# Will this change to a Trainium2 kernel pass its check?

The kernel runs 4 model parts in a row (aimv2, gmlpb, mamba370, rnnt) on the 8 cores of one Trainium2 chip. It is written with Tile and Bass and kept as a source tree under src/, which a build step joins into one file. The check builds it, runs it in the instruction-level simulator with the race detector on, and compares the outputs with a reference. The source before the change passes.

## The change

~~~diff
--- a/src/aimv2/dense.py
+++ b/src/aimv2/dense.py
@@ -60,7 +60,7 @@
         for _ in range(2):
             turned = turn.copy(nc.vector, k.dve)
         k.stream.issue("mwo01")
-        last = warm(k, k.bank[4], 8)
+        last = warm(k, k.bank[4], 18)
         finished(k, ["wposT", "bank0", "bank1"], turned, (k.pe, last))
         finished(k, "bank2", (k.act, done[2]), (k.pe, last))
 
--- a/src/aimv2/project.py
+++ b/src/aimv2/project.py
@@ -1,6 +1,7 @@
 from src.common.dims import ABC, ACT, ALU, D, F32
 from src.common.flips import flip, flip_out
 from src.common.norms import rstd
+from src.common.section import finished
 def project(k):
     nc, pe, dve = k.nc, k.pe, k.dve
     x0, x1 = k["x1_0"], k["x1_1"]
@@ -47,6 +48,7 @@
     act.hold(nc.vector, ready)
     c = dve(nc.vector.scalar_tensor_tensor(h1[:], x1[:], st[:, 5:6], k["gm_1"][:], ALU.mult, ALU.mult))
     dve.hold(nc.tensor, c)
+    finished(k, ["xo_0", "xo_1", "gm_0", "gm_1"], (dve, c))
     view, c = flip(k, k.bank[0], h1[:], 128, 4)
     pe.hold(nc.vector, c)
     for n in range(2):
--- a/src/common/exchange.py
+++ b/src/common/exchange.py
@@ -1,11 +1,9 @@
 def send(k, *moves):
     with k.tc.collective(replica_groups=[list(range(8))], shared_outs=[m[0] for m in moves], sems=len(moves)) as cc:
-        counts = []
         for sem, (out, src, pattern) in zip(cc.sems, moves):
             pattern, *sizes = pattern.split(";")
             how = "rearrange" if "S" in pattern.split("->")[0] else "repeat"
             sizes = {name: int(n) for name, n in (s.split("=") for s in sizes)}
-            counts.append(cc.remote_dma_broadcast_einops(out, src, remote_sem=sem, sizes=sizes or None, **{how: pattern}))
-        for sem, count, (out, _, _) in zip(cc.sems, counts, moves):
+            count = cc.remote_dma_broadcast_einops(out, src, remote_sem=sem, sizes=sizes or None, **{how: pattern})
             cc.wait_inc(sem, count, acquire=[out])
 
--- a/src/common/kit.py
+++ b/src/common/kit.py
@@ -17,10 +17,11 @@
         self.arena = Arena(tc.nc)
         self.bank = Banks(self)
         self.plan = {n: p for plan in plans for n, p in plan.items()}
-        self.kept, self.used, self.loose = {}, None, set()
+        self.kept, self.used = {}, None
         self.pe, self.act, self.dve, self.pool = self.engine_lanes = [Lane(tc, n) for n in ("pe", "act", "dve", "pool")]
         self.io = [Lane(tc, f"io{i}") for i in range(11)]
         self.lanes = [*self.engine_lanes, *self.io]
+        self.loose = set(self.io)
     def place(self, name, offset, shape, dtype=BF16):
         t = self.kept[name] = self.arena.place(name, offset, shape, dtype)
         if self.used is not None:
--- a/src/common/outputs.py
+++ b/src/common/outputs.py
@@ -1,25 +1,29 @@
 from src.common import exchange
 from src.common.dims import A, AB, ABC, BF16, CORES, D, SEQ
+def on_first(k):
+    return k.tc.If(k.nc.sync.partition_id() == 0)
 def gather(k, *sources):
     out = [k.nc.dram_tensor(name, [CORES, *t.shape], BF16) for name, t in sources]
     exchange.send(k, *[(g[:], t, "R p f -> S R p f") for g, (_, t) in zip(out, sources)])
     return out
 def store(k, out, g, rows):
     start = k.nc.sync.dma_start
-    start(out=out[0:480, :].rearrange("(i c j) f -> c i (j f)", c=CORES, j=SEQ), in_=g[:, 0:A, :].rearrange("c (i j) f -> c i (j f)", j=SEQ))
-    if rows >= AB:
+    with on_first(k):
+        start(out=out[0:480, :].rearrange("(i c j) f -> c i (j f)", c=CORES, j=SEQ), in_=g[:, 0:A, :].rearrange("c (i j) f -> c i (j f)", j=SEQ))
         start(out=out[480:512, :].rearrange("(c r) f -> c r f", c=8), in_=g[:, A:AB, :])
-    if rows >= ABC:
-        start(out=out[512:768, :].rearrange("(c r) f -> c r f", c=8), in_=g[:, AB:ABC, :])
+        if rows == ABC:
+            start(out=out[512:768, :].rearrange("(c r) f -> c r f", c=8), in_=g[:, AB:ABC, :])
 def gather_halves(k, y3):
     out = [k.nc.dram_tensor(f"y3_{h}", [CORES, 32, 512], BF16) for h in range(2)]
     exchange.send(k, *[(g[:], y3[:, h, :], "R (j t) f -> S R t (j f);j=4") for h, g in enumerate(out)])
     return out
 def store_halves(k, out, halves):
-    for h, g in enumerate(halves):
-        rows = out[240 * h:240 * h + 240, :].rearrange("(i c j) f -> c i (j f)", c=CORES, j=SEQ)
-        k.nc.sync.dma_start(out=rows, in_=g[:, 0:30, :].rearrange("c (i j) f -> c i (j f)", j=SEQ))
+    with on_first(k):
+        for h, g in enumerate(halves):
+            rows = out[240 * h:240 * h + 240, :].rearrange("(i c j) f -> c i (j f)", c=CORES, j=SEQ)
+            k.nc.sync.dma_start(out=rows, in_=g[:, 0:30, :].rearrange("c (i j) f -> c i (j f)", j=SEQ))
 def store_last(k, out, g):
-    for n in range(2):
-        k.nc.sync.dma_start(out=out[768:1280, 512 * n:512 * n + 512].rearrange("(c r) f -> c r f", c=8), in_=g[:, D * n:D * n + D, :])
+    with on_first(k):
+        for n in range(2):
+            k.nc.sync.dma_start(out=out[768:1280, 512 * n:512 * n + 512].rearrange("(c r) f -> c r f", c=8), in_=g[:, D * n:D * n + D, :])
 
--- a/src/gmlpb/dense_out.py
+++ b/src/gmlpb/dense_out.py
@@ -21,7 +21,8 @@
         pe.hold(nc.vector, c)
         c = dve(nc.vector.tensor_tensor(y[:], k.bank[5][0:ABC, :], k["y0_0"][:, 0:512], ALU.add))
         finished(k, "y1", (dve, c))
+        warm(k, k.bank[4], 8)
         finished(k, "send4", (dve, norm_in(k, c, k.bank[6])))
-        warm(k, k.bank[4], 8)
+        warm(k, k.bank[4], 18)
         tap_diagonals(k)
 
--- a/src/gmlpb/spatial.py
+++ b/src/gmlpb/spatial.py
@@ -21,5 +21,5 @@
         finished(k, "send3", copied[2], copied[3])
         for b in range(4):
             finished(k, f"bank{b}", (pe, pe.n), copied[b])
-        warm(k, k.bank[4], 8)
+        warm(k, k.bank[4], 12)
 
--- a/src/mamba370/link.py
+++ b/src/mamba370/link.py
@@ -22,7 +22,8 @@
     return dve(nc.vector.tensor_tensor(k["vd"][:].rearrange("p r h e -> p (r h) e"), ps.rearrange("p (g e) -> p g e", e=64), dt, ALU.mult))
 def links(k, ready, banks):
     nc, pe, dve, act = k.nc, k.pe, k.dve, k.act
-    dve.hold(nc.tensor, ready)
+    for lane, c in ready:
+        lane.hold(nc.tensor, c)
     places = ((banks[0], 0), (banks[1], 0), (banks[2], 0), (banks[1], 384))
     counts = {}
     for a in (0, 2, 1, 3):
@@ -32,9 +33,11 @@
     for a in (0, 2, 1, 3):
         bank, at = places[a]
         pe.hold(nc.vector, counts[3] if a == 1 else counts[a])
-        if a < 3:
-            lo, n = BEHIND[a]
-            dve(nc.vector.tensor_copy(k["gto"][:, lo:lo + n], bank[:, at + 128:at + 128 + n]))
         last = dve(nc.vector.tensor_tensor(k["gtd"][:, a, :], bank[:, at:at + 128], k["causal"][:], ALU.mult))
-    return last
+    dve.hold(nc.scalar, last)
+    for a in range(3):
+        bank, at = places[a]
+        lo, n = BEHIND[a]
+        copied = act(nc.scalar.copy(k["gto"][:, lo:lo + n], bank[:, at + 128:at + 128 + n]))
+    return last, copied
 
--- a/src/mamba370/mix.py
+++ b/src/mamba370/mix.py
@@ -2,9 +2,9 @@
 from src.common.lanes import Ring
 from src.mamba370.config import BEHIND, HEAD
 class Mix:
-    def __init__(self, k, banks, acc):
-        self.k, self.ring, self.acc = k, Ring(banks), acc
-        self.scaled, self.read, self.exp, self.freed, self.out = {}, {}, {}, 0, {}
+    def __init__(self, k, banks, columns):
+        self.k, self.ring, self.columns = k, Ring(banks), columns
+        self.scaled, self.read, self.exp, self.joined = {}, {}, {}, {}
     def spread(self, h, ready):
         k, nc = self.k, self.k.nc
         bank = self.ring.take(nc.tensor)
@@ -12,45 +12,49 @@
         c = k.pe(nc.tensor.matmul(bank[:], k["identf"][0:4, h:h + 1].to_broadcast([4, 128]), k["run"][:], start=True, stop=True))
         self.scaled[h] = (bank, c)
     def fade(self, h):
-        k, nc, rc = self.k, self.k.nc, self.k["runc"]
+        k, nc, rc, i = self.k, self.k.nc, self.k["runc"], h % 2
         bank, c = self.scaled[h]
         k.pe.hold(nc.vector, c)
+        k.dve.hold(nc.vector, self.columns)
+        k.dve.hold(nc.scalar, self.columns)
         if h:
             k.act.hold(nc.vector, self.exp[h - 1][0])
         for a in range(4):
             last = nc.vector.tensor_scalar(k["dg"][:, a, :], bank[:, 128 * a:128 * a + 128], rc[:, a, h:h + 1], 0.0, ALU.add, ALU.min)
         n = k.dve(last)
         k.pe.hold(nc.scalar, c)
-        k.dve.hold(nc.scalar, n)
-        diag = k.act(nc.scalar.activation(k["fdd"][:], k["dg"][:], ACT.Exp))
+        k.dve.hold(nc.scalar, max(n, self.joined.get(h - 2, 0)))
+        diag = k.act(nc.scalar.activation(k[f"fdd{i}"][:], k["dg"][:], ACT.Exp))
         for a, (lo, cols) in enumerate(BEHIND):
-            last = nc.scalar.activation(k["fdo"][:, lo:lo + cols], bank[:, 128 * a + 128:512], ACT.Exp, bias=rc[:, a, h:h + 1])
+            last = nc.scalar.activation(k[f"fdo{i}"][:, lo:lo + cols], bank[:, 128 * a + 128:512], ACT.Exp, bias=rc[:, a, h:h + 1])
         self.exp[h] = (diag, k.act(last))
         self.ring.give((k.act, self.exp[h][1]))
-        i = h % 2
-        k.act.hold(nc.vector, diag)
+    def join(self, h):
+        k, nc, i = self.k, self.k.nc, h % 2
+        k.act.hold(nc.vector, self.exp[h][1])
         if h > 1:
             k.pe.hold(nc.vector, self.read[h - 2])
-        k.dve(nc.vector.tensor_tensor(k[f"ltd{i}"][:], k["fdd"][:], k["gtd"][:], ALU.mult))
-        k.act.hold(nc.vector, self.exp[h][1])
-        self.freed = k.dve(nc.vector.tensor_tensor(k[f"lto{i}"][:], k["fdo"][:], k["gto"][:], ALU.mult))
+        k.dve(nc.vector.tensor_tensor(k[f"ltd{i}"][:], k[f"fdd{i}"][:], k["gtd"][:], ALU.mult))
+        self.joined[h] = k.dve(nc.vector.tensor_tensor(k[f"lto{i}"][:], k[f"fdo{i}"][:], k["gto"][:], ALU.mult))
     def product(self, h, ready):
         k, nc, i = self.k, self.k.nc, h % 2
         out = self.acc[h // 2][HEAD * i:HEAD * i + HEAD, :]
-        k.dve.hold(nc.tensor, max(self.freed, ready))
+        k.dve.hold(nc.tensor, max(self.joined[h], ready))
         for a in range(4):
             last = nc.tensor.matmul(out[:, 128 * a:128 * a + 128], k["vd"][:, a, h, :], k[f"ltd{i}"][:, a, :], start=a == 0, stop=False, skip_group_check=True)
             if a < 3:
                 lo, cols = BEHIND[a]
                 last = nc.tensor.matmul(out[:, 128 * a + 128:512], k["vd"][:, a, h, :], k[f"lto{i}"][:, lo:lo + cols], start=False, stop=a == 2, skip_group_check=True)
         self.read[h] = k.pe(last)
-    def finish(self, f):
+    def finish(self, f, engine, lane):
         k, nc, mix, send, zs = self.k, self.k.nc, self.k["mix"], self.k["send5"], self.k["zs"]
         k.pe.hold(nc.vector, self.read[2 * f + 1])
-        k.dve(nc.vector.scalar_tensor_tensor(mix[:], k["u"][:, f, :], k["skip"][:, f:f + 1], self.acc[f][:], ALU.mult, ALU.add))
-        k.dve.hold(nc.vector)
+        if f:
+            k.pool.hold(nc.vector)
+        c = k.dve(nc.vector.scalar_tensor_tensor(mix[:], k["u"][:, f, :], k["skip"][:, f:f + 1], self.acc[f][:], ALU.mult, ALU.add))
+        k.dve.hold(engine, c)
         view = lambda t: t.rearrange("p (i c j) -> p c i j", i=STEPS, c=CORES)
-        k.dve(nc.vector.tensor_tensor(send[:, :, f, 0:A].rearrange("p c (i j) -> p c i j", i=STEPS), view(mix[:, 0:480]), view(zs[:, f, 0:480]), ALU.mult))
+        lane(engine.tensor_tensor(send[:, :, f, 0:A].rearrange("p c (i j) -> p c i j", i=STEPS), view(mix[:, 0:480]), view(zs[:, f, 0:480]), ALU.mult))
         view = lambda t: t.rearrange("p (c j) -> p c j", c=CORES)
-        return k.dve(nc.vector.tensor_tensor(send[:, :, f, A:AB], view(mix[:, 480:512]), view(zs[:, f, 480:512]), ALU.mult))
+        return lane(engine.tensor_tensor(send[:, :, f, A:AB], view(mix[:, 480:512]), view(zs[:, f, 480:512]), ALU.mult))
 
--- a/src/mamba370/plan.py
+++ b/src/mamba370/plan.py
@@ -24,8 +24,10 @@
     "vd": (W + 52096, [128, 4, 4, 64], BF16),
     "gtd": (W + 54144, [128, 4, 128], BF16),
     "gto": (W + 55168, [128, 768], BF16),
-    "fdd": (W + 56704, [128, 4, 128], BF16),
-    "fdo": (W + 57728, [128, 768], BF16),
+    "fdd0": (W + 56704, [128, 4, 128], BF16),
+    "fdo0": (W + 57728, [128, 768], BF16),
+    "fdo1": (W + 16896, [128, 768], BF16),
+    "fdd1": (W + 18432, [128, 4, 128], BF16),
     "dg": (W + 59264, [128, 4, 128], F32),
     **{f"ltd{i}": (W + 61312 + 1024 * i, [128, 4, 128], BF16) for i in range(2)},
     **{f"lto{i}": (W + (63360 if i == 0 else 8192), [128, 768], BF16) for i in range(2)},
--- a/src/mamba370/sequence.py
+++ b/src/mamba370/sequence.py
@@ -1,5 +1,4 @@
-from src.aimv2.down import down_first, down_rest
-from src.common.feed import Feed
+from src.common.feed import warm
 from src.common.section import finished, section
 from src.mamba370 import link
 from src.mamba370.mix import Mix
@@ -13,41 +12,45 @@
             lane.hold(nc.tensor, c)
         ran = steps(k, p, k.bank[0])
         k.pe.hold(nc.sync)
-        k.stream.issue("rwo")
+        k.stream.issue("mwo10")
         nc.scalar.preload_act_table_set(EXP)
         p.tile(2, nc.scalar, k.act)
         p.tile(3, nc.vector, k.dve)
         p.tile(0, nc.scalar, k.act)
         p.conv(2)
-        cols = link.columns(k, ran, k.bank[0])
         p.tile(1, nc.scalar, k.act)
         p.conv(3)
-        mix = Mix(k, k.bank[5:7], None)
+        mix = Mix(k, k.bank[5:7], link.columns(k, ran, k.bank[0]))
         mix.spread(0, ran)
+        mix.fade(0)
         p.conv(0)
+        got, copied = link.links(k, [(k.dve, max(p.u[3], mix.columns)), *p.evac.values()], [k.bank[1], k.bank[2], k.bank[0]])
         p.conv(1)
-        got = link.links(k, p.u[3], [k.bank[1], k.bank[2], k.bank[0]])
+        mix.spread(1, ran)
+        mix.fade(1)
         vd = link.values(k, p.u[1], k.bank[7])
+        mix.join(0)
         mix.acc = k.bank[3:5]
+        k.dve.hold(nc.tensor, got)
+        k.act.hold(nc.tensor, copied)
+        p.gate(0, k.bank[1])
         k.dve.hold(nc.tensor, p.u[1])
-        mix.fade(0)
-        mix.spread(1, ran)
-        k.dve.hold(nc.tensor, got)
-        p.gate(0, k.bank[1])
+        mix.product(0, vd)
+        mix.spread(2, ran)
+        mix.join(1)
         p.gate(1, k.bank[2])
         k.stream.release("wf", k.pe, k.pe.n)
-        feed = Feed(down_first(k, 1, k.bank[7], 2), down_rest(k, k.bank[0]))
-        k.dve.hold(nc.tensor)
-        feed.take(3)
-        for h in range(4):
-            mix.product(h, vd)
-            feed.take(4)
-            if h < 3:
-                mix.fade(h + 1)
-                if h < 2:
-                    mix.spread(h + 2, ran)
-            if h % 2:
-                end = mix.finish(h // 2)
-        finished(k, "send5", (k.dve, end))
-        feed.drain()
+        mix.fade(2)
+        mix.product(1, vd)
+        mix.spread(3, ran)
+        first = mix.finish(0, nc.gpsimd, k.pool)
+        mix.join(2)
+        mix.fade(3)
+        mix.product(2, vd)
+        mix.join(3)
+        mix.product(3, vd)
+        end = mix.finish(1, nc.vector, k.dve)
+        finished(k, "send5", (k.dve, end), (k.pool, first))
+        k.stream.issue("mwo11")
+        warm(k, k.bank[0], 14)
 
--- a/src/rnnt/last.py
+++ b/src/rnnt/last.py
@@ -1,4 +1,5 @@
-from src.common.dims import SIGMOID, LN_EXP
+from src.aimv2.down import down_first, down_rest
+from src.common.dims import LN_EXP, SIGMOID
 from src.common.feed import Feed
 from src.common.section import finished, section
 from src.mamba370 import own
@@ -10,7 +11,6 @@
     nc = k.nc
     with section(k, "last"):
         rows = biases(k, k.io[2])
-        k.stream.issue("rdn1")
         padded = k.pool(nc.gpsimd.memset(k["trC"][:], 0.0))
         nc.scalar.preload_act_table_set(LN_EXP)
         gained, squared = own.gains_out(k)
@@ -20,13 +20,17 @@
         nc.scalar.preload_act_table_set(SIGMOID)
         first.drain()
         ready = k.dve.n
+        k.stream.issue("mwo11")
         k.io[2].hold(nc.tensor, rows)
         ready = drive(k, ready)
         k.io[2].hold(nc.vector, rows)
         k.pool.hold(nc.vector, padded)
-        rest = Feed(own.w_out(k, 1, gained, lambda: None, k.bank[1]))
+        k.stream.issue("rup0")
+        k.stream.issue("rdn0")
+        rest = Feed(own.w_out(k, 1, gained, lambda: None, k.bank[1]), down_first(k, 1, k.bank[7], 2), down_rest(k, k.bank[0]))
         end = loop(k, ready, rest)
         rest.drain()
+        k.stream.issue("rdn1")
         nc.scalar.preload_act_table_set(LN_EXP)
         end = mlp(k, end)
         finished(k, "y3", (k.dve, end))
--- a/src/rnnt/loop.py
+++ b/src/rnnt/loop.py
@@ -41,7 +41,7 @@
             act(nc.scalar.activation((rg if bank is a else zg)[:], bank[:, 128:256] if bank is a else bank[:, 0:128], ACT.Sigmoid))
         if i + 1 < STEPS:
             drive_part(k, i + 1)
-        feed.take()
+        feed.take(3)
         act.hold(nc.vector, act.n - 1)
         dve(nc.vector.tensor_tensor(rn[:], rg[:], a[:, 0:128], ALU.mult))
         dve.hold(nc.vector)
--- a/src/rnnt/plan.py
+++ b/src/rnnt/plan.py
@@ -3,22 +3,22 @@
 from src.rnnt.config import DIM, GATES
 PLAN = {
     "rrow": (W + 16896, [1, GATES], BF16),
-    "rxT": (W, [128, 4, A], BF16),
-    "drive": (W + 512, [A, 3, DIM], BF16),
-    "trT": (W + 3584, [128, STEPS + 1, 128], BF16),
-    "state0": (W + 28672, [128, 128], F32),
-    "state1": (W + 29184, [128, 128], F32),
-    "hb": (W + 29696, [128, 128], BF16),
-    **{n: (W + 29952 + 512 * i, [128, 128], F32) for i, n in enumerate(("rg", "zg", "ng", "rn", "rn2", "zh", "omz", "nt"))},
-    "trC": (W + 34048, [128, 4, 64], BF16),
+    "rxT": (W + 41760, [128, 4, A], BF16),
+    "drive": (W + 42272, [A, 3, DIM], BF16),
+    "trT": (W + 45344, [128, STEPS + 1, 128], BF16),
+    "state0": (W + 48160, [128, 128], F32),
+    "state1": (W + 48672, [128, 128], F32),
+    "hb": (W + 49184, [128, 128], BF16),
+    **{n: (W + 49440 + 512 * i, [128, 128], F32) for i, n in enumerate(("rg", "zg", "ng", "rn", "rn2", "zh", "omz", "nt"))},
+    "trC": (W + 53536, [128, 4, 64], BF16),
     "bo": (W + 19968, [128, 128], BF16),
     "bmd": (W + 20224, [128, 128], BF16),
-    "x3": (W + 34560, [128, 2, 128], F32),
-    "rhn": (W + 35584, [128, 2, 128], BF16),
-    "rhT": (W + 36096, [128, 4, 64], BF16),
-    "rtmp": (W + 36608, [128, 4, 64], F32),
-    "rhid": (W + 37632, [128, 16, 64], BF16),
-    "y3": (W + 39680, [128, 2, 128], BF16),
-    "rstats": (W + 40192, [128, 24], F32),
+    "x3": (W + 54048, [128, 2, 128], F32),
+    "rhn": (W + 55072, [128, 2, 128], BF16),
+    "rhT": (W + 55584, [128, 4, 64], BF16),
+    "rtmp": (W + 56096, [128, 4, 64], F32),
+    "rhid": (W + 57120, [128, 16, 64], BF16),
+    "y3": (W + 59168, [128, 2, 128], BF16),
+    "rstats": (W + 59680, [128, 24], F32),
 }
 
--- a/src/schedule.py
+++ b/src/schedule.py
@@ -12,7 +12,7 @@
 from src.rnnt.last import last
 from src.rnnt import loads as rnnt_loads
 LOADS = [*gmlpb_loads.POSITION, *aimv2_loads.FIRST, *mamba_loads.W_IN, *aimv2_loads.DOWN[0], *gmlpb_loads.W_IN, *gmlpb_loads.W_OUT,
-         *aimv2_loads.DOWN[1], *mamba_loads.W_OUT[0], *rnnt_loads.GATES, *rnnt_loads.DENSE[:2], *mamba_loads.W_OUT[1], *rnnt_loads.DENSE[2:]]
+         *aimv2_loads.DOWN[1], *mamba_loads.W_OUT[0], *rnnt_loads.GATES, *mamba_loads.W_OUT[1], *rnnt_loads.DENSE]
 SLOT = [*range(14), 0,
         1, 2, 3,
         4, 5, 6,
@@ -20,7 +20,8 @@
         12, 13, 0,
         1, 2,
         7, 8, 9, 10,
-        11, 3, 4, 5, 6, 12, 13]
+        11, 3,
+        7, 8, 1, 2, 11]
 def run(k):
     outs = k.outs
     consts.build(k)
@@ -35,14 +36,15 @@
     exchange.send(k, (k["recv3"][:], k["send3"][:], "R f S q t -> S f R q t"))
     dense_out(k)
     exchange.send(k, (k["recv4"][:], k["send4"][:], "R p q l -> S p R q l"))
+    y1, = outputs.gather(k, ("y1_all", k["y1"][:]))
     sequence(k)
     exchange.send(k, (k["recv5"][:], k["send5"][:], "R p S f l -> S p R f l"))
     last(k)
-    first, rest, y1 = outputs.gather(k, ("y0_first", k["y0_0"][:]), ("y0_rest", k["y0_1"][:]), ("y1_all", k["y1"][:]))
-    outputs.store(k, outs[0], first, ABC)
-    outputs.store_last(k, outs[0], rest)
     outputs.store(k, outs[1], y1, ABC)
     y2, = outputs.gather(k, ("y2_all", k["y2"][:]))
     outputs.store(k, outs[2], y2, AB)
+    first, rest = outputs.gather(k, ("y0_first", k["y0_0"][:]), ("y0_rest", k["y0_1"][:]))
+    outputs.store(k, outs[0], first, ABC)
+    outputs.store_last(k, outs[0], rest)
     outputs.store_halves(k, outs[3], outputs.gather_halves(k, k["y3"]))
 
~~~

## Review

The diff moves link.columns to the constructor of Mix and makes fade wait on self.columns through dve holds. It also changes links to a list of pairs and evacuations. The first question, from the hunk on src/mamba370/link.py: what does columns return, which bank and tiles does it touch, and what do links and values wait for?

~~~text
$ cat -n src/mamba370/link.py | sed -n '1,42p'
1	from src.common.dims import ALU, BF16
2	from src.mamba370.config import BEHIND, T
3	def columns(k, ready, bank):
4	    nc, pe, dve = k.nc, k.pe, k.dve
5	    dve.hold(nc.tensor, ready)
6	    for r in range(4):
7	        for i, src in enumerate(("run", "dt")):
8	            last = nc.tensor.transpose(bank[:, 16 * i + 4 * r:16 * i + 4 * r + 4], k[src][:, 128 * r:128 * r + 128], k["identf"][0:4, 0:4])
9	    pe.hold(nc.vector, pe(last))
10	    dve(nc.vector.tensor_scalar(k["runc"][:], bank[:, 0:16].rearrange("p (r h) -> p r h", r=4), -1.0, None, ALU.mult))
11	    return dve(nc.vector.tensor_copy(k["dtc"][:], bank[:, 16:32].rearrange("p (r h) -> p r h", r=4)))
12	def values(k, ready, bank):
13	    nc, pe, dve = k.nc, k.pe, k.dve
14	    dve.hold(nc.tensor, ready)
15	    ps = bank[:].bitcast(BF16)
16	    for r in range(4):
17	        for f in range(2):
18	            last = nc.tensor.transpose(ps[:, 256 * r + 128 * f:256 * r + 128 * f + 128], k["u"][:, f, 128 * r:128 * r + 128], k["ident"][:])
19	    pe.hold(nc.vector, pe(last))
20	    dve.hold(nc.vector)
21	    dt = k["dtc"][:].rearrange("p r h -> p (r h)").unsqueeze(2).to_broadcast([128, 16, 64])
22	    return dve(nc.vector.tensor_tensor(k["vd"][:].rearrange("p r h e -> p (r h) e"), ps.rearrange("p (g e) -> p g e", e=64), dt, ALU.mult))
23	def links(k, ready, banks):
24	    nc, pe, dve, act = k.nc, k.pe, k.dve, k.act
25	    dve.hold(nc.tensor, ready)
26	    places = ((banks[0], 0), (banks[1], 0), (banks[2], 0), (banks[1], 384))
27	    counts = {}
28	    for a in (0, 2, 1, 3):
29	        bank, at = places[a]
30	        t0 = 128 * a
31	        counts[a] = pe(nc.tensor.matmul(bank[:, at:at + T - t0], k["u"][:, 2, t0:t0 + 128], k["u"][:, 3, t0:T], start=True, stop=True))
32	    for a in (0, 2, 1, 3):
33	        bank, at = places[a]
34	        pe.hold(nc.vector, counts[3] if a == 1 else counts[a])
35	        if a < 3:
36	            lo, n = BEHIND[a]
37	            dve(nc.vector.tensor_copy(k["gto"][:, lo:lo + n], bank[:, at + 128:at + 128 + n]))
38	        last = dve(nc.vector.tensor_tensor(k["gtd"][:, a, :], bank[:, at:at + 128], k["causal"][:], ALU.mult))
39	    return last
~~~

In src/mamba370/link.py columns ends on a DVE copy from its bank, and link.links formerly wrote gto on nc.vector at line 37. After the change gto is written by nc.scalar and read in Mix.join on nc.vector, where join waits for exp[h][1] and, for h > 1, also for PE's read[h-2]. Two hazards are named: gto read in join(0) before its copy, and Pool against DVE on mix. From the Ring import in the mix.py hunk: what do hold and Ring count?

~~~text
$ cat -n src/common/lanes.py | sed -n '1,60p'
1	class Lane:
2	    def __init__(self, tc, name):
3	        self.sem, self.n, self.seen = tc.alloc_semaphore(name), 0, {}
4	    def restart(self):
5	        self.n, self.seen = 0, {}
6	    def __call__(self, inst, by=1):
7	        inst.then_inc(self.sem, by)
8	        self.n += by
9	        return self.n
10	    def dma(self, inst):
11	        return self(inst, 16)
12	    def hold(self, engine, count=None):
13	        count = self.n if count is None else count
14	        if count > self.seen.get(engine.engine, 0):
15	            engine.wait_ge(self.sem, count)
16	            self.seen[engine.engine] = count
17	class Ring:
18	    def __init__(self, items):
19	        self.items, self.turn = list(items), -1
20	        self.credit = [None] * len(self.items)
21	    def restart(self):
22	        self.credit = [None] * len(self.items)
23	    def take(self, *engines):
24	        self.turn += 1
25	        credit = self.credit[self.turn % len(self.items)]
26	        for lane, count in credit or ():
27	            for engine in engines:
28	                lane.hold(engine, count)
29	        return self.items[self.turn % len(self.items)]
30	    def give(self, *credit, back=0):
31	        self.credit[(self.turn - back) % len(self.items)] = credit
~~~

The same diff hunk of src/mamba370/sequence.py places conv(0), conv(1), tile and gate around the links. Which file defines these, and which lines mention gto, fdd, fdo or evac?

~~~text
$ grep -rnE 'def (conv|tile|gate|steps|spread|warm|finished|section)\b|evac|"gto"|fdd|fdo|BEHIND' src
src/common/section.py:3:def section(k, name):
src/common/section.py:18:def finished(k, names, *at):
src/common/feed.py:20:def warm(k, bank, n, columns=512):
src/mamba370/mix.py:3:from src.mamba370.config import BEHIND, HEAD
src/mamba370/mix.py:8:    def spread(self, h, ready):
src/mamba370/mix.py:25:        diag = k.act(nc.scalar.activation(k["fdd"][:], k["dg"][:], ACT.Exp))
src/mamba370/mix.py:26:        for a, (lo, cols) in enumerate(BEHIND):
src/mamba370/mix.py:27:            last = nc.scalar.activation(k["fdo"][:, lo:lo + cols], bank[:, 128 * a + 128:512], ACT.Exp, bias=rc[:, a, h:h + 1])
src/mamba370/mix.py:34:        k.dve(nc.vector.tensor_tensor(k[f"ltd{i}"][:], k["fdd"][:], k["gtd"][:], ALU.mult))
src/mamba370/mix.py:36:        self.freed = k.dve(nc.vector.tensor_tensor(k[f"lto{i}"][:], k["fdo"][:], k["gto"][:], ALU.mult))
src/mamba370/mix.py:44:                lo, cols = BEHIND[a]
src/mamba370/link.py:2:from src.mamba370.config import BEHIND, T
src/mamba370/link.py:36:            lo, n = BEHIND[a]
src/mamba370/link.py:37:            dve(nc.vector.tensor_copy(k["gto"][:, lo:lo + n], bank[:, at + 128:at + 128 + n]))
src/mamba370/config.py:3:BEHIND = [(0, 384), (384, 256), (640, 128)]
src/mamba370/project.py:15:        self.k, self.ring, self.conv_ring, self.evac, self.turned = k, Ring(banks), Ring(conv_banks), {}, 0
src/mamba370/project.py:22:    def tile(self, f, engine, lane):
src/mamba370/project.py:29:        self.evac[f] = (lane, n)
src/mamba370/project.py:30:    def conv(self, f):
src/mamba370/project.py:32:        lane, n = self.evac[f]
src/mamba370/project.py:38:    def gate(self, f, bank):
src/mamba370/project.py:50:def steps(k, project, bank):
src/mamba370/plan.py:26:    "gto": (W + 55168, [128, 768], BF16),
src/mamba370/plan.py:27:    "fdd": (W + 56704, [128, 4, 128], BF16),
src/mamba370/plan.py:28:    "fdo": (W + 57728, [128, 768], BF16),
~~~

Lane.hold waits for the given count, skips counts already seen, and is one engine's wait only. Project in src/mamba370/project.py owns tile, conv, gate and evac. In the new sequence exp[0] is counted before links copies gto, so join(0) seems to wait for an older Act count. Does conv(1) or steps put a later Act wait on nc.vector, and which banks and tiles do they use?

~~~text
$ cat -n src/mamba370/project.py | sed -n '1,80p'
1	from src.common.dims import A, AB, ACT, ALU, CORES, STEPS
2	from src.common.lanes import Ring
3	from src.mamba370.config import DT, T, VAL, Z
4	def in_order(k):
5	    nc, recv, hT = k.nc, k["recv4"], k["mhT"]
6	    k.pool(nc.gpsimd.memset(k["pre"][:, :, 0:4], 0.0))
7	    ready = []
8	    for t, (engine, lane) in enumerate(((nc.vector, k.dve), (nc.scalar, k.act), (nc.vector, k.dve), (nc.gpsimd, k.pool))):
9	        copy = engine.copy if engine is nc.scalar else engine.tensor_copy
10	        ready.append((lane, lane(copy(hT[:, t, 0:480].rearrange("p (i c j) -> p i c j", i=STEPS, c=CORES), recv[:, :, t, 0:A].rearrange("p c (i j) -> p i c j", i=STEPS)))))
11	    ready.append((k.dve, k.dve(nc.vector.tensor_copy(hT[:, :, 480:512].rearrange("p k (c j) -> p k c j", c=CORES), recv[:, :, :, A:AB].rearrange("p c k j -> p k c j")))))
12	    return ready
13	class Project:
14	    def __init__(self, k, banks, conv_banks):
15	        self.k, self.ring, self.conv_ring, self.evac, self.turned = k, Ring(banks), Ring(conv_banks), {}, 0
16	        self.u, self.last = {}, {}
17	    def dense(self, bank, lo, m):
18	        k = self.k
19	        for kt in range(4):
20	            last = k.nc.tensor.matmul(bank[0:m, :], k["wf"][:, kt, lo:lo + m], k["mhT"][:, kt, :], start=kt == 0, stop=kt == 3)
21	        return k.pe(last)
22	    def tile(self, f, engine, lane):
23	        k, bank = self.k, self.ring.take(self.k.nc.tensor)
24	        c = self.dense(bank, VAL + 128 * f, 128)
25	        k.pe.hold(engine, c)
26	        copy = engine.copy if engine is k.nc.scalar else engine.tensor_copy
27	        n = lane(copy(k["pre"][:, f, 4:516], bank[:]))
28	        self.ring.give((lane, n))
29	        self.evac[f] = (lane, n)
30	    def conv(self, f):
31	        k, nc, bank = self.k, self.k.nc, self.conv_ring.take(self.k.nc.tensor)
32	        lane, n = self.evac[f]
33	        lane.hold(nc.tensor, n)
34	        for j in range(4):
35	            last = nc.tensor.matmul(bank[:], k["dtap"][:, 4 * f + j, :], k["pre"][:, f, 1 + j:513 + j], start=j == 0, stop=j == 3)
36	        self.u[f] = self.silu(k["u"][:, f, :], bank, k.pe(last))
37	        self.conv_ring.give((k.dve, self.u[f]))
38	    def gate(self, f, bank):
39	        c = self.dense(bank, Z + 128 * f, 128)
40	        return self.silu(self.k["zs"][:, f, :], bank, c)
41	    def silu(self, out, bank, ready):
42	        k, th = self.k, self.k[f"th{self.turned % 2}"]
43	        k.pe.hold(k.nc.scalar, ready)
44	        k.dve.hold(k.nc.scalar, self.last.get(self.turned % 2, 0))
45	        c = k.act(k.nc.scalar.activation(th[:], bank[:], ACT.Tanh))
46	        k.act.hold(k.nc.vector, c)
47	        self.last[self.turned % 2] = n = k.dve(k.nc.vector.scalar_tensor_tensor(out, th[:], 1.0, bank[:], ALU.add, ALU.mult))
48	        self.turned += 1
49	        return n
50	def steps(k, project, bank):
51	    nc, act, dve, pe = k.nc, k.act, k.dve, k.pe
52	    hf, xb, ab, dt, run = (k[n] for n in ("hf", "xb", "ab", "dt", "run"))
53	    pe.hold(nc.vector, project.dense(bank, DT, 4))
54	    c = dve(nc.vector.tensor_scalar(xb[:], bank[0:4, :], hf[:, 0:1], None, ALU.add))
55	    dve.hold(nc.scalar, c)
56	    act(nc.scalar.activation(ab[:], xb[:], ACT.Abs))
57	    act.hold(nc.scalar)
58	    act(nc.scalar.activation(ab[:], ab[:], ACT.Exp, scale=-1.0))
59	    act.hold(nc.scalar)
60	    c = act(nc.scalar.activation(ab[:], ab[:], ACT.Ln, bias=1.0))
61	    act.hold(nc.vector, c)
62	    dve(nc.vector.scalar_tensor_tensor(dt[:], xb[:], 0.0, ab[:], ALU.max, ALU.add))
63	    dve.hold(nc.vector)
64	    dve(nc.vector.tensor_scalar(xb[:], dt[:], hf[:, 1:2], -1.0, ALU.mult, ALU.mult))
65	    dve.hold(nc.vector)
66	    return dve(nc.vector.tensor_tensor_scan(run[:], k["ones"][0:4, 0:1].to_broadcast([4, T]), xb[:], 0.0, ALU.mult, ALU.add))
~~~

conv(1) waits on nc.vector for a Tanh count behind the gto copies in the same Act order, and join(0) follows, so the gto read is ordered; values adds a DVE self-wait covering gtd. Mix.finish waits for Pool before it rewrites mix. Open: memory of moved tiles, slots of the weight stream, loose lanes. From k.loose and section in the diff: what does the section boundary wait for and reset?

~~~text
$ cat -n src/common/section.py | sed -n '1,60p'
1	from contextlib import contextmanager
2	@contextmanager
3	def section(k, name):
4	    for lane in k.lanes:
5	        lane.restart()
6	    k.stream.restart()
7	    k.used, k.early, done = {}, {}, {}
8	    with k.tc.tile_critical(name=name, done=done):
9	        yield
10	        ends = [(lane, lane.n) for lane in k.lanes if lane.n and lane not in k.loose]
11	        for tensor_name, tensor in k.used.items():
12	            for lane, count in k.early.get(tensor_name, ends):
13	                done.setdefault((lane.sem, count), []).append(tensor[:])
14	        for lane in k.lanes:
15	            if lane.n:
16	                done.setdefault((lane.sem, lane.n), [])
17	    k.used = None
18	def finished(k, names, *at):
19	    for n in [names] if isinstance(names, str) else names:
20	        k.early[n] = at
~~~

section restarts the lanes, then lists lane ends for used tensors unless a name in k.early overrides them; lanes in k.loose are left out of ends, and the changed Kit puts all io lanes there. From the src/common/kit.py hunk: how are streams, loose lanes and used tensors kept, and what does __getitem__ place?

~~~text
$ cat -n src/common/kit.py | sed -n '1,60p'
1	from src.common.arena import Arena
2	from src.common.dims import BF16
3	from src.common.lanes import Lane
4	class Banks:
5	    def __init__(self, k):
6	        self.k = k
7	    def __getitem__(self, b):
8	        if isinstance(b, slice):
9	            return [self[i] for i in range(8)[b]]
10	        if self.k.used is not None:
11	            self.k.used[f"bank{b}"] = self.k.arena.bank[b]
12	        return self.k.arena.bank[b]
13	class Kit:
14	    def __init__(self, tc, ins, outs, plans):
15	        self.tc, self.nc = tc, tc.nc
16	        self.ins, self.outs = {n: t[:] for n, t in ins.items()}, [o[:] for o in outs]
17	        self.arena = Arena(tc.nc)
18	        self.bank = Banks(self)
19	        self.plan = {n: p for plan in plans for n, p in plan.items()}
20	        self.kept, self.used, self.loose = {}, None, set()
21	        self.pe, self.act, self.dve, self.pool = self.engine_lanes = [Lane(tc, n) for n in ("pe", "act", "dve", "pool")]
22	        self.io = [Lane(tc, f"io{i}") for i in range(11)]
23	        self.lanes = [*self.engine_lanes, *self.io]
24	    def place(self, name, offset, shape, dtype=BF16):
25	        t = self.kept[name] = self.arena.place(name, offset, shape, dtype)
26	        if self.used is not None:
27	            self.used[name] = t
28	        return t
29	    def __getitem__(self, name):
30	        if name not in self.kept:
31	            return self.place(name, *self.plan[name])
32	        if self.used is not None:
33	            self.used[name] = self.kept[name]
34	        return self.kept[name]
~~~

Kit fills loose with an empty set before the change, and used tensors are recorded by name in every section. With io lanes loose, a tensor loaded or read by DMA in a section is reported finished at engine counts alone, unless a finished call names other counts for it. Which lines of src use io lanes, loose, stream.issue or stream.release, and does any DMA end a section unwaited?

~~~text
$ grep -rnE 'io\[|\.io\b|io, |loose|\.dma\(|dma_start|stream\.|Feed\(|warm\(k' src
src/aimv2/down.py:6:        k.stream.ready(nc.tensor, f"down{n}{f // 8}")
src/aimv2/down.py:11:                k.stream.release(f"down{n}{j}", pe, c, last=False)
src/aimv2/down.py:22:            k.stream.ready(nc.tensor, f"down{n}{f // 8}")
src/aimv2/down.py:28:                    k.stream.release(f"down{n}{j}", pe, c)
src/aimv2/norm.py:17:        self.ready[i] = self.k.io[i % XT].n
src/aimv2/norm.py:22:            k.io[i % XT].hold(nc.vector, self.ready[i])
src/aimv2/norm.py:27:            k.io[i % XT].hold(nc.scalar, self.ready[i])
src/aimv2/norm.py:39:        k.io[i % XT].hold(nc.vector, self.ready[i])
src/aimv2/project.py:10:            k.stream.ready(nc.tensor, f"wo{h // 4}")
src/aimv2/project.py:20:        k.stream.release(f"wo{j}", pe, c)
src/aimv2/dense.py:15:        rows = constants(k, k.io[0])
src/aimv2/dense.py:18:        k.stream.issue("wpg")
src/aimv2/dense.py:19:        k.stream.take(nc.vector)
src/aimv2/dense.py:28:                k.stream.issue(ISSUE[g])
src/aimv2/dense.py:39:        warm(k, k.bank[0], 4)
src/aimv2/dense.py:44:        k.io[0].hold(nc.tensor, rows)
src/aimv2/dense.py:45:        k.io[0].hold(nc.vector, rows)
src/aimv2/dense.py:62:        k.stream.issue("mwo01")
src/aimv2/dense.py:63:        last = warm(k, k.bank[4], 8)
src/aimv2/attention.py:20:        ga, w = k.io[XT], k.io[XT + 1:]
src/aimv2/attention.py:21:        ga.dma(nc.sync.dma_start(out=k["garows"][:], in_=k.ins["aimv2_g_a"].rearrange("(k p) -> k p", p=128)))
src/aimv2/attention.py:29:        warm(k, k.bank[7], 8)
src/aimv2/attention.py:30:        feed, scaled = Feed(), {}
src/aimv2/attention.py:47:        own = own_rows(k, k.io[XT + 4])
src/aimv2/attention.py:49:        rows = vectors.load(k, k.io[XT + 5])
src/aimv2/attention.py:50:        k.stream.issue("up4")
src/aimv2/attention.py:64:        k.stream.issue("wzv")
src/aimv2/attention.py:79:        finished(k, list(vectors.PLAN), (k.io[XT + 5], rows))
src/aimv2/attention.py:80:        finished(k, ["xo_0", "xo_1", "gm_0", "gm_1"], (k.io[XT + 4], own))
src/aimv2/loads.py:17:    k.io[i % XT].dma(k.nc.sync.dma_start(out=k[f"xt{i % XT}"][:], in_=k.ins["aimv2_x"][128 * i:128 * i + 128, :]))
src/aimv2/loads.py:19:    lane.dma(k.nc.sync.dma_start(out=k["wqkv"][:, :, i, :], in_=k.ins[f"aimv2_w_{'qkv'[i]}"].rearrange("(k p) n -> p k n", p=128)))
src/aimv2/loads.py:24:    lane.dma(nc.gpsimd.dma_start(out=abc[0:A, :], in_=x[0:480, :].rearrange("(i r) f -> i r f", i=10)[:, bass.ds(pid * 6, 6), :]))
src/aimv2/loads.py:26:        lane.dma(nc.gpsimd.dma_start(out=out, in_=x[lo:hi, :][bass.ds(pid * n, n), :]))
src/aimv2/loads.py:28:        lane.dma(nc.gpsimd.dma_start(out=d[D * n:D * n + D, :], in_=x[768:1280, 512 * n:512 * n + 512][bass.ds(pid * D, D), :]))
src/aimv2/loads.py:29:        lane.dma(nc.gpsimd.dma_start(out=k["gm_1"][D * n:D * n + D, :], in_=g[512 * n:512 * n + 512].partition_broadcast(D)))
src/aimv2/loads.py:30:    lane.dma(nc.gpsimd.dma_start(out=k["gm_0"][:], in_=g.partition_broadcast(ABC)))
src/aimv2/gate_up.py:20:                k.stream.ready(nc.tensor, name)
src/aimv2/gate_up.py:29:                        k.stream.release(name, pe, c)
src/common/section.py:6:    k.stream.restart()
src/common/section.py:10:        ends = [(lane, lane.n) for lane in k.lanes if lane.n and lane not in k.loose]
(97 lines in all)
~~~

The 40 lines printed show finished calls with io counts for the vectors and for xo and gm in attention.py, none for xt, wqkv or garows, and were cut before the rest of src, so other io users remain open. The diff also reorders LOADS, changes SLOT and issues mwo11 twice. Which lines define the slots, issue, take, release and the load names such as rdn1, rup0, mwo10 and mwo11?

~~~text
$ grep -rnE 'slot|SLOT|class Stream|def (issue|take|release|ready|restart|free)|mwo|"r(dn|up|wo|wi|wh|ih|hh)|rdn|rup|rwo|self\.(at|order|credit|loaded|issued|taken|next)|stream\.(issue|release|ready|take)\(.*"(wf|r|m)' src
src/main.py:25:    k.stream = Stream(k, schedule.LOADS, schedule.SLOT)
src/aimv2/dense.py:62:        k.stream.issue("mwo01")
src/aimv2/attend.py:7:        self.freed, self.read, self.exp, self.slot, self.turn = {}, {}, {}, {}, 0
src/aimv2/attend.py:23:            self.slot[b, r0 + j] = s
src/aimv2/attend.py:31:            s = self.slot[b, r]
src/schedule.py:16:SLOT = [*range(14), 0,
src/common/arena.py:9:SLOT = 8 * KB
src/common/arena.py:10:SLOTS = 14
src/common/arena.py:11:EXTRA = RING + SLOT * SLOTS
src/common/feed.py:6:    def take(self, n=1):
src/common/stream.py:1:from src.common.arena import RING, SLOT, SLOTS
src/common/stream.py:4:class Stream:
src/common/stream.py:5:    def __init__(self, k, loads, slots):
src/common/stream.py:6:        self.k, self.loads, self.next = k, loads, 0
src/common/stream.py:7:        self.lane = [Lane(k.tc, f"slot{s}") for s in range(SLOTS)]
src/common/stream.py:8:        self.slot = {load[0]: s for load, s in zip(loads, slots, strict=True)}
src/common/stream.py:10:        self.credit, self.arrival = {}, {}
src/common/stream.py:13:    def restart(self):
src/common/stream.py:14:        self.credit, self.arrival = {}, {}
src/common/stream.py:15:    def take(self, engine):
src/common/stream.py:16:        name, shape, _ = self.loads[self.next]
src/common/stream.py:17:        s = self.slot[name]
src/common/stream.py:20:        for lane, count in self.credit.pop(s, ()):
src/common/stream.py:23:        self.next += 1
src/common/stream.py:24:        return self.k.place(name, RING + SLOT * s, shape)
src/common/stream.py:25:    def issue(self, upto):
src/common/stream.py:27:        while upto not in self.holder.values() or self.holder[self.slot[upto]] != upto:
src/common/stream.py:28:            name, _, parts = self.loads[self.next]
src/common/stream.py:29:            t, lane = self.take(k.nc.sync), self.lane[self.slot[name]]
src/common/stream.py:34:    def ready(self, engine, *names):
src/common/stream.py:37:                self.lane[self.slot[name]].hold(engine, self.arrival[name])
src/common/stream.py:38:    def release(self, name, lane, count, last=True):
src/common/stream.py:39:        s = self.slot[name]
src/common/stream.py:43:            self.credit[s] = ((lane, count),)
src/common/lanes.py:4:    def restart(self):
src/common/lanes.py:20:        self.credit = [None] * len(self.items)
src/common/lanes.py:21:    def restart(self):
src/common/lanes.py:22:        self.credit = [None] * len(self.items)
src/common/lanes.py:23:    def take(self, *engines):
src/common/lanes.py:25:        credit = self.credit[self.turn % len(self.items)]
(65 lines in all)
~~~

The grep pointed to Stream in src/common/stream.py and did not print the slot owner of every load. issue loops until the holder of the slot matches its name, so a repeated mwo11 and an order change need a look. How does issue stop, what does ready read after a section restart, and what happens when a slot still held is taken?

~~~text
$ cat -n src/common/stream.py | sed -n '1,45p'
1	from src.common.arena import RING, SLOT, SLOTS
2	from src.common.lanes import Lane
3	from src.common.section import finished
4	class Stream:
5	    def __init__(self, k, loads, slots):
6	        self.k, self.loads, self.next = k, loads, 0
7	        self.lane = [Lane(k.tc, f"slot{s}") for s in range(SLOTS)]
8	        self.slot = {load[0]: s for load, s in zip(loads, slots, strict=True)}
9	        self.holder, self.freed = {}, set()
10	        self.credit, self.arrival = {}, {}
11	        k.lanes += self.lane
12	        k.loose |= set(self.lane)
13	    def restart(self):
14	        self.credit, self.arrival = {}, {}
15	    def take(self, engine):
16	        name, shape, _ = self.loads[self.next]
17	        s = self.slot[name]
18	        old = self.holder.get(s)
19	        assert old is None or old in self.freed, f"{name} would overwrite {old}, which is still in use"
20	        for lane, count in self.credit.pop(s, ()):
21	            lane.hold(engine, count)
22	        self.holder[s] = name
23	        self.next += 1
24	        return self.k.place(name, RING + SLOT * s, shape)
25	    def issue(self, upto):
26	        k = self.k
27	        while upto not in self.holder.values() or self.holder[self.slot[upto]] != upto:
28	            name, _, parts = self.loads[self.next]
29	            t, lane = self.take(k.nc.sync), self.lane[self.slot[name]]
30	            for where, src in parts(k):
31	                lane.dma(k.nc.sync.dma_start(out=t[where], in_=src))
32	            self.arrival[name] = lane.n
33	            finished(k, name, (lane, lane.n))
34	    def ready(self, engine, *names):
35	        for name in names:
36	            if name in self.arrival:
37	                self.lane[self.slot[name]].hold(engine, self.arrival[name])
38	    def release(self, name, lane, count, last=True):
39	        s = self.slot[name]
40	        arrived = [(self.lane[s], self.arrival[name])] if name in self.arrival else []
41	        finished(self.k, name, *arrived, (lane, count))
42	        if last:
43	            self.credit[s] = ((lane, count),)
44	            self.freed.add(name)
~~~

issue stops when the named load holds its slot, so the second mwo11 is idle if the first ran; take asserts that the old holder was released and waits for its credit. Still open: rnnt tiles moved to W + 41760, fdo1 at W + 16896 and fdd1 at W + 18432. From the src/mamba370/plan.py hunk: which tiles lie at those bytes?

~~~text
$ cat -n src/mamba370/plan.py | sed -n '1,50p'
1	from src.common.arena import EXTRA, RECV
2	from src.common.arena import WORK as W
3	from src.common.dims import AB, BF16, CORES, F32
4	from src.mamba370.config import DIM, T
5	PLAN = {
6	    "dtap": (W + 41728, [128, 16, 128], BF16),
7	    "hn": (W + 16896, [AB, 512], BF16),
8	    "mjunk": (W + 17920, [AB, 512], BF16),
9	    "send4": (W + 18944, [128, 4, AB], BF16),
10	    "mstats": (W + 64896, [128, 8], F32),
11	    "recv4": (RECV + 8704, [128, CORES, 4, AB], BF16),
12	    "mhT": (W + 20448, [128, 4, T], BF16),
13	    "pre": (W + 24544, [128, 4, 516], BF16),
14	    "u": (W + 28672, [128, 4, T], BF16),
15	    "zs": (W + 9728, [128, 2, T], BF16),
16	    "xb": (EXTRA, [4, T], F32),
17	    "ab": (EXTRA + 2048, [4, T], F32),
18	    "dt": (EXTRA + 4096, [4, T], F32),
19	    "run": (W + 47872, [4, T], F32),
20	    "th0": (W + 49920, [128, T], BF16),
21	    "th1": (W + 50944, [128, T], BF16),
22	    "runc": (W + 51968, [128, 4, 4], F32),
23	    "dtc": (W + 52032, [128, 4, 4], F32),
24	    "vd": (W + 52096, [128, 4, 4, 64], BF16),
25	    "gtd": (W + 54144, [128, 4, 128], BF16),
26	    "gto": (W + 55168, [128, 768], BF16),
27	    "fdd": (W + 56704, [128, 4, 128], BF16),
28	    "fdo": (W + 57728, [128, 768], BF16),
29	    "dg": (W + 59264, [128, 4, 128], F32),
30	    **{f"ltd{i}": (W + 61312 + 1024 * i, [128, 4, 128], BF16) for i in range(2)},
31	    **{f"lto{i}": (W + (63360 if i == 0 else 8192), [128, 768], BF16) for i in range(2)},
32	    "mix": (W + 6144, [128, T], F32),
33	    "send5": (EXTRA + 6144, [128, CORES, 2, AB], BF16),
34	    "recv5": (RECV + 12800, [128, CORES, 2, AB], BF16),
35	    "mg": (W + 24576, [128, 16, AB], BF16),
36	    "sq": (W + 26624, [128, 16, AB], BF16),
37	    "y2": (W + 22528, [AB, DIM], BF16),
38	}
~~~

The old plan has dtap ending at W + 45824 and run starting at W + 47872; trT in the changed rnnt plan starts at W + 45344, so it covers the bytes between. The steps of spread(1) also lost a wait for p.u[1]. Which plan lines place live tiles from W + 24000 to W + 47999, and which banks does Project receive?

~~~text
$ grep -rnE 'Project\(|W \+ \(?(2[4-9]|3[0-9]|4[0-7])[0-9]{3}|[(] *k, *p, *k.bank|"(hT|h1T|hidT|gT|act|hid|y0_.|y1|x1_.|u1|g|acc)[^"]*": \(' src
src/aimv2/plan.py:7:    "hT": (W, [128, 8, T], BF16),
src/aimv2/plan.py:9:    "qT": (W + 26624, [128, T], BF16),
src/aimv2/plan.py:10:    "kT": (W + 29184, [128, T], BF16),
src/aimv2/plan.py:11:    "v": (W + 31744, [128, 10, 132], BF16),
src/aimv2/plan.py:12:    "garows": (W + 34400, [8, 128], BF16),
src/aimv2/plan.py:13:    "ga": (W + 34400 + 256, [128, 8], F32),
src/aimv2/plan.py:14:    "stats1": (W + 34688, [128, 2, 16], F32),
src/aimv2/plan.py:15:    "junk0": (W + 34816, [128, DIM], BF16),
src/aimv2/plan.py:16:    "junk1": (W + 36864, [128, DIM], BF16),
src/aimv2/plan.py:17:    **{f"xn{i}": (W + 38912 + 2048 * i, [128, DIM], BF16) for i in range(XN)},
src/aimv2/plan.py:18:    **{f"xt{i}": (W + 47104 + 2048 * i, [128, DIM], BF16) for i in range(XT)},
src/aimv2/plan.py:19:    **{f"pT{i}": (W + 38912 + 1024 * i, [128, 512], BF16) for i in range(PT)},
src/aimv2/plan.py:20:    "diag": (W + 47104, [128, 4, 128], BF16),
src/aimv2/plan.py:31:    "x1_0": (W, [ABC, DIM], F32),
src/aimv2/plan.py:32:    "x1_1": (W + 4096, [128, 512], F32),
src/aimv2/plan.py:36:    "y0_0": (W + 12352, [ABC, DIM], BF16),
src/aimv2/plan.py:37:    "y0_1": (W + 14400, [128, 512], BF16),
src/aimv2/plan.py:39:    "hid": (W + 32768, [128, 22, OWN], BF16),
src/aimv2/plan.py:40:    "sg0": (W + 39808, [128, 3, OWN], BF16),
src/aimv2/plan.py:41:    "sg1": (W + 40768, [128, 3, OWN], BF16),
src/aimv2/plan.py:44:    "gm_0": (W + 62208, [ABC, DIM], BF16),
src/aimv2/plan.py:45:    "gm_1": (W + 64256, [128, 512], BF16),
src/common/vectors.py:16:    "ghalf": (CONST + 4640, [128, 4], F32),
src/gmlpb/plan.py:8:    "y1": (W + 15552, [ABC, DIM], BF16),
src/gmlpb/plan.py:10:    "gs": (W + 41728, [ABC, HALF], BF16),
src/gmlpb/plan.py:11:    "bs": (W + 44800, [ABC, HALF], BF16),
src/gmlpb/plan.py:12:    "brow": (W + 47872, [128, HALF], BF16),
src/gmlpb/plan.py:13:    "gxn": (W + 50976, [ABC, DIM], BF16),
src/gmlpb/plan.py:14:    "ghT": (W + 52000, [128, 4, ABC], BF16),
src/gmlpb/plan.py:15:    "gstats": (W + 52768, [ABC, 32], F32),
src/gmlpb/plan.py:16:    "gv": (W + 52896, [ABC, HALF], F32),
src/gmlpb/plan.py:19:    "gvn": (W + 59040, [ABC, HALF], BF16),
src/mamba370/sequence.py:11:        p = Project(k, k.bank[1:3], k.bank[3:5])
src/mamba370/sequence.py:14:        ran = steps(k, p, k.bank[0])
src/mamba370/plan.py:6:    "dtap": (W + 41728, [128, 16, 128], BF16),
src/mamba370/plan.py:13:    "pre": (W + 24544, [128, 4, 516], BF16),
src/mamba370/plan.py:14:    "u": (W + 28672, [128, 4, T], BF16),
src/mamba370/plan.py:19:    "run": (W + 47872, [4, T], F32),
src/mamba370/plan.py:25:    "gtd": (W + 54144, [128, 4, 128], BF16),
src/mamba370/plan.py:26:    "gto": (W + 55168, [128, 768], BF16),
(54 lines in all)
~~~

Project has banks 1 to 4, so spread on 5 and 6 needs no p.u[1] wait; hid lies at W + 32768, below the moved rnnt tiles, and x1_0 and x1_1 keep the first W bytes they vacate. Open: bank 7 and bank 0 of down inside the rnnt loop, and slot releases. Which banks, loads and releases do the src/rnnt lines show?

~~~text
$ grep -rnE 'bank\[|stream\.(release|ready|issue)|Feed\(|"r[a-z]+[0-9]?"?,|DENSE|GATES =|ring|\("r|f"r' src/rnnt
src/rnnt/drive.py:7:    view, c = flip(k, k.bank[7], k["y2"][0:A, 0:512], A, 4)
src/rnnt/drive.py:10:        ps = k.bank[2 + i]
src/rnnt/drive.py:11:        k.stream.ready(nc.tensor, "rin0", "rin1")
src/rnnt/drive.py:13:            nc.tensor.matmul(ps[0:A, :], xT[:, kt, :], k[f"rin{kt // 2}"][:, kt % 2, gate, :], start=kt == 0, stop=False)
src/rnnt/drive.py:22:        k.stream.release(f"rin{h}", pe, c)
src/rnnt/last.py:13:        k.stream.issue("rdn1")
src/rnnt/last.py:17:        first = Feed(own.w_out(k, 0, gained, lambda: k.act.hold(nc.vector, scale), k.bank[0]))
src/rnnt/last.py:19:        scale = own.sums(k, squared, k.bank[1])
src/rnnt/last.py:27:        rest = Feed(own.w_out(k, 1, gained, lambda: None, k.bank[1]))
src/rnnt/loop.py:6:    pt = k.bank[6][:].bitcast(BF16)
src/rnnt/loop.py:14:    a, z = (k.bank[b] for b in BANKS[i % 2])
src/rnnt/loop.py:24:    hb, rg, zg, ng, rn, rn2, zh, omz, nt = (k[n] for n in ("hb", "rg", "zg", "ng", "rn", "rn2", "zh", "omz", "nt"))
src/rnnt/loop.py:29:    k.stream.ready(nc.tensor, "rback0", "rback1")
src/rnnt/loop.py:32:        a, z = (k.bank[b] for b in BANKS[i % 2])
src/rnnt/loop.py:38:                    w = k[f"rback{kt // 2}"][:, kt % 2, gates, 128 * g:128 * g + 128]
src/rnnt/loop.py:39:                    last = mm(k, bank[32 * g:32 * g + 32, cols], k["trT"][:, i, 32 * kt:32 * kt + 32], w, False, kt == 3)
src/rnnt/loop.py:41:            act(nc.scalar.activation((rg if bank is a else zg)[:], bank[:, 128:256] if bank is a else bank[:, 0:128], ACT.Sigmoid))
src/rnnt/loop.py:61:        k.stream.release(f"rback{h}", pe, pe.n)
src/rnnt/mlp.py:8:    k.stream.ready(k.nc.tensor, "rwo")
src/rnnt/mlp.py:11:            out, cols = k.bank[2 * h][32 * j:32 * j + 32, 0:128], slice(128 * j, 128 * j + 128)
src/rnnt/mlp.py:20:    dve(nc.vector.tensor_tensor(x3[:, h, :], k.bank[2 * h][:, 0:128], k["bo"][:], ALU.add))
src/rnnt/mlp.py:30:    c = pe(nc.tensor.matmul(k.bank[1][:, 0:2], k["fold4"][:], rows[:, 0], start=True, stop=True))
src/rnnt/mlp.py:32:    dve(nc.vector.tensor_copy(mean, k.bank[1][:, 0:2]))
src/rnnt/mlp.py:39:    c = pe(nc.tensor.matmul(k.bank[1][:, 0:2], k["fold4"][:], spread, start=True, stop=True))
src/rnnt/mlp.py:40:    act.hold(nc.vector, rstd(k, st[:, 20:22], k.bank[1][:, 0:2], [(pe, c)]))
src/rnnt/mlp.py:44:    ps = k.bank[7][:].bitcast(BF16)
src/rnnt/mlp.py:56:    k.stream.ready(nc.tensor, "rup0", "rup1", "rdn0", "rdn1")
src/rnnt/mlp.py:59:        bank = k.bank[2 + g]
src/rnnt/mlp.py:63:                last = nc.tensor.matmul(bank[:, 64 * i:64 * i + 64], k[f"rup{f // 8}"][:, kt, 128 * (f % 8):128 * (f % 8) + 128], k["rhT"][:, kt], start=kt == 0, stop=kt == 3)
src/rnnt/mlp.py:69:            dve(nc.vector.tensor_tensor(k["rtmp"][:], bank[:, 0:256].rearrange("p (i t) -> p i t", i=4), bias[:, 4 * g:4 * g + 4].unsqueeze(2).to_broadcast([128, 4, 64]), ALU.add))
src/rnnt/mlp.py:75:                last = nc.scalar.activation(out[:, i], bank[:, 64 * i:64 * i + 64], ACT.Relu, bias=bias[:, 4 * g + i:4 * g + i + 1])
src/rnnt/mlp.py:79:    nc, pe, dve, bank = k.nc, k.pe, k.dve, k.bank[6]
src/rnnt/mlp.py:86:                last = mm(k, bank[32 * j:32 * j + 32, 128 * h:128 * h + 128], k["rhid"][:, f, 32 * h:32 * h + 32], k[f"rdn{f // 8}"][:, f % 8, 128 * j:128 * j + 128],
src/rnnt/mlp.py:89:    for name in ("rwo", "rup0", "rup1", "rdn0", "rdn1"):
src/rnnt/mlp.py:90:        k.stream.release(name, pe, c)
src/rnnt/mlp.py:93:    return dve(nc.vector.tensor_tensor(k["y3"][:], bank[:, 0:256].rearrange("p (h f) -> p h f", h=2), k["x3"][:], ALU.add))
src/rnnt/plan.py:12:    **{n: (W + 29952 + 512 * i, [128, 128], F32) for i, n in enumerate(("rg", "zg", "ng", "rn", "rn2", "zh", "omz", "nt"))},
src/rnnt/loads.py:13:GATES = [(f"rin{h}", [128, 2, 3, 512], _gates("rnnt_w_in", h, [(0, 0, 3)])) for h in range(2)]
src/rnnt/loads.py:14:GATES += [(f"rback{h}", [128, 2, 3, 512], _gates("rnnt_w_back", h, [(0, 2, 1), (1, 0, 2)])) for h in range(2)]
src/rnnt/loads.py:15:DENSE = [("rwo", [128, 4, 512], _plain("rnnt_w_o", 0, 512, 0, 512))]
(42 lines in all)
~~~

rin0 and rin1 are released in src/rnnt/drive.py line 22 before the moved issue calls; mlp reuses bank 0 (lines 11 and 20), and the lines seen do not show its wait against the last down_rest read, nor the loop's BANKS values. Does the check accept the changed kernel, with these two points, the If around output stores and the other users of io lanes weighed as open?

## Verdict

1. gto moves from DVE to Act. join(0) waits for exp[0], which is older than the copies, but conv(1) (project.py 45-46) makes DVE wait for a later Tanh. values (link.py 20) adds the DVE self-wait that covers gtd.
2. The two fdd and fdo pairs are guarded by joined[h-2]; ltd and lto by read[h-2]; Pool's read of mix by the Pool hold in finish(1), before its write of mix.
3. Project has banks 1-4 and spread 5-6. The links wait for every evacuation, and for columns on bank 0. The gates wait for got and copied.
4. fdd1 and fdo1 fill W+16896 to W+19456, over hn, mjunk and send4, of the earlier section; y1 ends at W+16576.
5. The rnnt tiles leave x1 (W to W+6144) and hid (from W+32768) to down, now inside last. Their new range begins above sg1, which ends at W+41728.
6. Stream.take asserts that the old holder is released. drive releases rin0 and rin1 before rup0 is issued; the second mwo11 stops at once if still held. Releases of mwo00, mwo01 and mwo10 were not read; likely in own.w_out.
7. Loose io lanes: attention names io ends for the vectors, xo and gm, dense.py 44-45 and last hold the rows. Others are open.
8. Open and weighing most: the last down_rest read of bank 0 against mlp's write there, BANKS, finished in aimv2/project.py, and the If around stores. No line read shows a failure; likely all are ordered.

Forecast: passes.

## The check

~~~text
tile_stack_aimv2_gmlpb_mamba370_rnnt.py: 50 modules, 1852 lines
Relative error of output 0 in the simulator: 3.386e-03
Relative error of output 1 in the simulator: 5.303e-03
Relative error of output 2 in the simulator: 7.127e-03
Relative error of output 3 in the simulator: 8.397e-03
1 passed
~~~

## What the pass rests on

The check passed with relative errors of 3.386e-03 to 8.397e-03, so the points left open caused no failure. In finish(0), Pool now reads mix for send5, and finish(1) lets DVE rewrite the same bytes. Does any order other than the Pool hold in finish protect that read?

The change gives finish(0) to Pool: its two tensor_tensor operations read mix, which DVE wrote. mix is one tile at W + 6144, and finish(1) makes DVE write it again. The k.pool.hold(nc.vector) under if f is the wait that puts this second write behind Pool's reads. In the lines read of fade, join and product, DVE waits for PE and Act counts and none of those engines waits for Pool in between. Without it the second write and Pool's reads of mix have no order, so the race detector should report them.

~~~diff
--- a/src/mamba370/mix.py
+++ b/src/mamba370/mix.py
@@ -49,8 +49,6 @@
     def finish(self, f, engine, lane):
         k, nc, mix, send, zs = self.k, self.k.nc, self.k["mix"], self.k["send5"], self.k["zs"]
         k.pe.hold(nc.vector, self.read[2 * f + 1])
-        if f:
-            k.pool.hold(nc.vector)
         c = k.dve(nc.vector.scalar_tensor_tensor(mix[:], k["u"][:, f, :], k["skip"][:, f:f + 1], self.acc[f][:], ALU.mult, ALU.add))
         k.dve.hold(engine, c)
         view = lambda t: t.rearrange("p (i c j) -> p c i j", i=STEPS, c=CORES)
~~~

data race: the race detector stops the run with a RaceCondition on mix between the DVE scalar_tensor_tensor of finish(1) and a Pool tensor_tensor of finish(0) that reads mix in src/mamba370/mix.py.

~~~text
tile_stack_aimv2_gmlpb_mamba370_rnnt.py: 50 modules, 1850 lines
E   concourse.bass_interp.WorkerRaceCondition: Worker process crashed during simulation: 1 (exit code 1), 2 (exit code 1), 3 (exit code 1), 4 (exit code 1), 5 (exit code 1), 6 (exit code 1), 7 (exit code 1), 8 (exit code 1)
E   Worker 1 raised bass_rust.RaceCondition: Single-core race (core 0)
E   WRITE(timed_kernel/mix_2551) without proper synchronization with prior op READ(timed_kernel/mix_2551) which is Pool instruction #96, but this WRITE is only synchronized with Pool instructions through #95.
E   Prior Instruction I-2556 :  PL TensorTensor wait:S[dve]>=157 out=[dt.bfloat16@timed_kernel/send5_2552_set:[[1024, 128], [128, 8], [1, 60]]] in=[dt.float32@timed_kernel/mix_2551_set:[[512, 128], [6, 8], [48, 10], [1, 6]], dt.bfloat16@timed_kernel/zs_2505_set:[[1024, 128], [6, 8], [48, 10], [1, 6]]] op=AluOpType.mult  update:S[pool]++1 layer=timed_kernel
E   Current Instruction I-2592 : DVE TensorScalarPtr wait:S[pe]>=174 out=[dt.float32@timed_kernel/mix_2551_set:[[512, 128], [1, 512]]] in=[dt.bfloat16@timed_kernel/u_2380_set+512:[[2048, 128], [1, 512]], dt.bfloat16@timed_kernel/skip_527_set+1:[[2, 128], [1, 1]], dt.float32@bank4_set:[[512, 128], [1, 512]]] op0=AluOpType.mult reverse0=False op1=AluOpType.add reverse1=False apply_transpose=False is_tensor_scalar_addr=False is_scalar_tensor_tensor=True is_tensor_tensor_scan=False negate_second_output=False  update:S[dve]++1 layer=timed_kernel
E   Prior READ AP: PhysicalAccessPattern(ap=[[512, 128], [6, 8], [48, 10], [1, 6]], offset=0, dtype=dt.float32, dynamic_ap_info=None, memref='timed_kernel/mix_2551', memsetref='timed_kernel/mix_2551_set', shape_register=None, bass_ap=None)
E   Current WRITE AP: PhysicalAccessPattern(ap=[[512, 128], [1, 512]], offset=0, dtype=dt.float32, dynamic_ap_info=None, memref='timed_kernel/mix_2551', memsetref='timed_kernel/mix_2551_set', shape_register=None, bass_ap=None)
E   Shadow view of prior READ:1840
E   Shadow view of current WRITE:1839
E   Prior Instruction Traceback:
E     File "test_sim_stack_aimv2_gmlpb_mamba370_rnnt.py", line 1161, in test_tile_stack_aimv2_gmlpb_mamba370_rnnt
E       _rtest()
E     File "test_sim_stack_aimv2_gmlpb_mamba370_rnnt.py", line 867, in test_tile_stack_aimv2_gmlpb_mamba370_rnnt
E       _ret = tile_stack_aimv2_gmlpb_mamba370_rnnt_kernel(tc, ins, outs)
E     File "src/main.py:26, in tile_stack_aimv2_gmlpb_mamba370_rnnt_kernel
E       schedule__run(k)
E     File "src/schedule.py:40, in schedule__run
E       mamba370_sequence__sequence(k)
E     File "src/mamba370/sequence.py:46, in mamba370_sequence__sequence
E       first = mix.finish(0, nc.gpsimd, k.pool)
E     File "src/mamba370/mix.py:55, in finish
E       lane(engine.tensor_tensor(send[:, :, f, 0:common_dims__A].rearrange("p c (i j) -> p c i j", i=common_dims__STEPS), view(mix[:, 0:480]), view(zs[:, f, 0:480]), common_dims__ALU.mult))
E   Current Instruction Traceback:
E     File "test_sim_stack_aimv2_gmlpb_mamba370_rnnt.py", line 1161, in test_tile_stack_aimv2_gmlpb_mamba370_rnnt
E       _rtest()
E     File "test_sim_stack_aimv2_gmlpb_mamba370_rnnt.py", line 867, in test_tile_stack_aimv2_gmlpb_mamba370_rnnt
E       _ret = tile_stack_aimv2_gmlpb_mamba370_rnnt_kernel(tc, ins, outs)
E     File "src/main.py:26, in tile_stack_aimv2_gmlpb_mamba370_rnnt_kernel
E       schedule__run(k)
E     File "src/schedule.py:40, in schedule__run
E       mamba370_sequence__sequence(k)
E     File "src/mamba370/sequence.py:52, in mamba370_sequence__sequence
E       end = mix.finish(1, nc.vector, k.dve)
E     File "src/mamba370/mix.py:52, in finish
E       c = k.dve(nc.vector.scalar_tensor_tensor(mix[:], k["u"][:, f, :], k["skip"][:, f:f + 1], self.acc[f][:], common_dims__ALU.mult, common_dims__ALU.add))
E   caused by RuntimeError: in instruction I-2592: OpDebugInfo(OpDebugInfoData { op_name: None, tensorizer_id: None, filename: Some("tile_stack_aimv2_gmlpb_mamba370_rnnt.py"), lineno: Some(1303), bass_funcname: Some("mamba370_mix__Mix.finish"), kernel_name: Some("test_tile_stack_aimv2_gmlpb_mamba370_rnnt:timed_kernel"), 
E   (The other workers' errors are in this exception's `raised`, and on stderr.)
1 failed
~~~

## Why

In src/mamba370/mix.py, finish(0) now lets Pool read mix while it fills send5, and finish(1) lets DVE write mix again. The line k.pool.hold(nc.vector) under if f makes DVE wait on the pool semaphore before that write. With this wait the kernel passed; with it alone removed, the race detector raised RaceCondition: the DVE write was synchronized with Pool instructions only through #95, while the read of mix was #96. The runs isolate this wait alone; the gto copies on Act, the moved rnnt tiles, the stream slots, the loose io lanes and the output stores passed with it but were not isolated. Across these versions, the rewrite of mix held where DVE waited for Pool's reads, and failed where Pool read and DVE did not wait.

Read before the verdict: src/mamba370/link.py:1-42, src/common/lanes.py:1-60, src/mamba370/project.py:1-80, src/common/section.py:1-60, src/common/kit.py:1-60, src/common/stream.py:1-45, src/mamba370/plan.py:1-50.
